# Will this change to a Trainium2 kernel pass its check?

The kernel runs 3 model parts in a row (gemma, jetmoe, whisper) on the 8 cores of one Trainium2 chip. It is written with Tile and Bass and kept as a source tree under src/, which a build step joins into one file. The check builds it, runs it in the instruction-level simulator with the race detector on, and compares the outputs with a reference. The source before the change passes.

## The change

~~~diff
--- a/src/schedule.py
+++ b/src/schedule.py
@@ -1,6 +1,6 @@
 from src.common.handover import in_place, to_everyone
 from src.common.order import Warm, look_back
-from src.gemma.config import NT
+from src.gemma.config import NG, NT
 from src.gemma.order_attention import attention_half
 from src.gemma.down import output_columns, store as store_gemma
 from src.gemma.plan import place_output
@@ -19,30 +19,30 @@
     background, before_x, cross_half, first_norm, first_residual, mlp_half as whisper_mlp, queries, self_attention,
 )
 from src.whisper.plan import open_exchange, place_first, place_late, place_middle, place_small, place_x
-def early_pieces(j, end, window=1):
+def early_pieces(j, end, parts=1):
     first = len(j.ring.slots)
     add_slots(j, end)
-    load_ring(j, first, end, window=window, parts=4)
+    load_ring(j, first, end, window=2, parts=parts)
 def gemma(g, j):
     attention_half(g)
     place_gates(j)
     load_gates(j)
     first_units(g)
     other_units(g, 1)
-    j.pieces = weight_pieces(j.ins)
-    place_ring(j)
-    early_pieces(j, 2)
     other_units(g, 2)
 def gemma_to_jetmoe(g, j):
     place_output(g)
     j.x = in_place(g.out_all, D_JETMOE)
+    j.pieces = weight_pieces(j.ins)
+    place_ring(j)
+    look_back(g.nc, [g.hid[NT - 1, NG - 1]])
     early_pieces(j, 3)
     down_tile(g, 0)
     first_part(j)
-    early_pieces(j, 5, window=8)
+    early_pieces(j, 5)
     down_tile(g, 1)
     second_part(j)
-    early_pieces(j, EARLY)
+    early_pieces(j, EARLY, parts=4)
     down_tile(g, 2)
     third_part(j)
     down_tile(g, 3, lambda: fourth_part(j))
~~~

## Review

The change moves the JetMoE weight ring from gemma to gemma_to_jetmoe and adds a look_back on g.hid. What does src/schedule.py hold around these functions, and in what order are they called?

~~~text
$ cat -n src/schedule.py | sed -n '1,80p'
1	from src.common.handover import in_place, to_everyone
2	from src.common.order import Warm, look_back
3	from src.gemma.config import NT
4	from src.gemma.order_attention import attention_half
5	from src.gemma.down import output_columns, store as store_gemma
6	from src.gemma.plan import place_output
7	from src.gemma.order_mlp import down_tile, end as end_gemma, first_units, last_share, other_units
8	from src.jetmoe.combine import store, sum_batch
9	from src.jetmoe.config import D as D_JETMOE, EARLY, LAST, OWN, RING, TB, batch_columns
10	from src.jetmoe.loads import load_gates, load_ring, weight_pieces
11	from src.jetmoe.order import (
12	    begin_start, end, fall_back, first_part, fourth_part, gather, last_rows, last_sums, last_tiles, load_counts,
13	    projections, rows, second_part, shared_tile, third_part, turn_half,
14	)
15	from src.jetmoe.plan import add_slots, place_gates, place_last_bank, place_ring
16	from src.whisper.config import D as D_WHISPER
17	from src.whisper.loads import load_first
18	from src.whisper.order import (
19	    background, before_x, cross_half, first_norm, first_residual, mlp_half as whisper_mlp, queries, self_attention,
20	)
21	from src.whisper.plan import open_exchange, place_first, place_late, place_middle, place_small, place_x
22	def early_pieces(j, end, window=1):
23	    first = len(j.ring.slots)
24	    add_slots(j, end)
25	    load_ring(j, first, end, window=window, parts=4)
26	def gemma(g, j):
27	    attention_half(g)
28	    place_gates(j)
29	    load_gates(j)
30	    first_units(g)
31	    other_units(g, 1)
32	    j.pieces = weight_pieces(j.ins)
33	    place_ring(j)
34	    early_pieces(j, 2)
35	    other_units(g, 2)
36	def gemma_to_jetmoe(g, j):
37	    place_output(g)
38	    j.x = in_place(g.out_all, D_JETMOE)
39	    early_pieces(j, 3)
40	    down_tile(g, 0)
41	    first_part(j)
42	    early_pieces(j, 5, window=8)
43	    down_tile(g, 1)
44	    second_part(j)
45	    early_pieces(j, EARLY)
46	    down_tile(g, 2)
47	    third_part(j)
48	    down_tile(g, 3, lambda: fourth_part(j))
49	    begin_start(j)
50	    turn_half(j, 0, 0)
51	    last_share(g)
52	    gather(j, 0)
53	    output_columns(g, 2)
54	    turn_half(j, 0, 1)
55	    gather(j, 1)
56	    turn_half(j, 1, 0)
57	    output_columns(g, 3)
58	    place_last_bank(j)
59	    turn_half(j, 1, 1)
60	    shared_tile(j, 0)
61	    gather(j, 2)
62	    turn_half(j, 2, 0)
63	    shared_tile(j, 1)
64	    turn_half(j, 2, 1)
65	    load_counts(j)
66	    end_gemma(g)
67	def jetmoe(g, j, w):
68	    store_gemma(g, range(NT - 1))
69	    look_back(g.nc, [g.out_all[NT - 1]])
70	    add_slots(j, RING)
71	    load_ring(j, EARLY, RING)
72	    store_gemma(g, [NT - 1])
73	    last_tiles(j)
74	    g.map.free("rows")
75	    j.map.free("hidden")
76	    fall_back(j)
77	    j.map.free("keep", "temp")
78	    load_ring(j, RING, None)
79	    place_x(w)
80	    projections(j, w.x_landing)
~~~

The change touches place_ring, add_slots, load_ring, look_back and weight_pieces. Where is each of these defined and used in src/?

~~~text
$ grep -rnE 'place_ring|add_slots|load_ring|look_back|weight_pieces|EARLY|\.ring\b|class Warm' src
src/jetmoe/down.py:31:        piece = k.ring.take(k.nc.tensor, 2 * N_PIECES + n)
src/jetmoe/down.py:72:    slots = k.ring.holding(2 * N_PIECES, 2 * N_PIECES + len(DOWN))
src/jetmoe/config.py:30:EARLY = 7
src/jetmoe/plan.py:2:from src.common.ring import Ring
src/jetmoe/plan.py:31:def place_ring(k):
src/jetmoe/plan.py:32:    k.ring = Ring(k.sems, RING)
src/jetmoe/plan.py:33:def add_slots(k, end):
src/jetmoe/plan.py:34:    for n in range(len(k.ring.slots), end):
src/jetmoe/plan.py:35:        k.ring.slots.append(k.map.tile(f"slot{n}", f"slot{n}", [P, PIECE]))
src/jetmoe/routed.py:1:from src.common.ring import Blocks, Signals
src/jetmoe/routed.py:15:        self.freed = k.ring.freed
src/jetmoe/routed.py:28:        self.blocks = Blocks(k.ring, k.nc.tensor, phase * N_PIECES, N_PIECES, BLOCKS_PER_PIECE)
src/jetmoe/routed.py:69:    slots = k.ring.holding(0, N_PIECES)
src/jetmoe/routed.py:81:    slots = k.ring.holding(N_PIECES, 2 * N_PIECES)
src/jetmoe/loads.py:17:def load_ring(k, first, end, **how):
src/jetmoe/loads.py:18:    k.stream.section(f"ring{first}", [k.ring.feed(first, k.pieces[first:end], **how)])
src/jetmoe/loads.py:23:def weight_pieces(ins):
src/whisper/order.py:1:from src.common.order import Background, look_back
src/whisper/order.py:147:    look_back(k.nc, [k.x_landing, *k.w_qkv, *k.w_ck, *k.mem[:4], k.w_oO, k.w_oC, k.rowsB, k.rowsO, k.b_up])
src/schedule.py:2:from src.common.order import Warm, look_back
src/schedule.py:9:from src.jetmoe.config import D as D_JETMOE, EARLY, LAST, OWN, RING, TB, batch_columns
src/schedule.py:10:from src.jetmoe.loads import load_gates, load_ring, weight_pieces
src/schedule.py:15:from src.jetmoe.plan import add_slots, place_gates, place_last_bank, place_ring
src/schedule.py:23:    first = len(j.ring.slots)
src/schedule.py:24:    add_slots(j, end)
src/schedule.py:25:    load_ring(j, first, end, window=window, parts=4)
src/schedule.py:32:    j.pieces = weight_pieces(j.ins)
src/schedule.py:33:    place_ring(j)
src/schedule.py:45:    early_pieces(j, EARLY)
src/schedule.py:69:    look_back(g.nc, [g.out_all[NT - 1]])
src/schedule.py:70:    add_slots(j, RING)
src/schedule.py:71:    load_ring(j, EARLY, RING)
src/schedule.py:78:    load_ring(j, RING, None)
src/common/order.py:17:def look_back(nc, tiles):
src/common/order.py:24:class Warm:
src/common/ring.py:10:        return self.ring.holding(self.first, self.first + len(self.sources))
src/common/ring.py:12:        ring = self.ring
src/common/ring.py:59:        self.ring, self.engine, self.first, self.per_piece = ring, engine, first, per_piece
src/common/ring.py:64:            self.pieces.append(self.ring.take(self.engine, self.first + len(self.pieces)))
src/common/ring.py:69:        return [] if self.left[i] else [self.ring.freed]
~~~

The order is gemma, then gemma_to_jetmoe; slots 0 to 1 were loaded between other_units(g, 1) and other_units(g, 2), and now come after place_output. How does Ring feed pieces, count increments, and use window and parts?

~~~text
$ cat -n src/common/ring.py | sed -n '1,80p'
1	from dataclasses import dataclass
2	@dataclass
3	class Feed:
4	    ring: "Ring"
5	    first: int
6	    sources: list
7	    window: int = None
8	    parts: int = 1
9	    def listed(self):
10	        return self.ring.holding(self.first, self.first + len(self.sources))
11	    def load(self, sync):
12	        ring = self.ring
13	        for i, (src, shape) in enumerate(self.sources, self.first):
14	            if i >= ring.count:
15	                sync.wait_ge(ring.freed, i - ring.count + 1)
16	            size = 1
17	            for extent in shape:
18	                size *= extent
19	            dst = ring.slots[i % ring.count][:, 0:size]
20	            if len(shape) == 2:
21	                dst = dst.rearrange("p (a d) -> p a d", a=shape[0])
22	            step = dst.shape[1] // self.parts
23	            for at in range(0, dst.shape[1], step):
24	                if self.window and len(ring.dues) >= self.window:
25	                    sync.wait_ge(*ring.dues[-self.window])
26	                sem = ring.due(i)
27	                sync.dma_start(out=dst[:, at : at + step], in_=src[:, at : at + step]).then_inc(sem, 16)
28	class Ring:
29	    def __init__(self, sems, count):
30	        self.count, self.slots = count, []
31	        self.fed = sems.many("fed", count)
32	        self.freed = sems.one("freed")
33	        self.counts = [0] * count
34	        self.dues = []
35	        self.complete = {}
36	    def holding(self, first, end):
37	        return [self.slots[i % self.count] for i in range(first, min(end, first + self.count))]
38	    def feed(self, first, sources, window=None, parts=1):
39	        return Feed(self, first, sources, window, parts)
40	    def due(self, i):
41	        n = i % self.count
42	        self.counts[n] += 16
43	        self.complete[i] = self.fed[n], self.counts[n]
44	        self.dues.append(self.complete[i])
45	        return self.fed[n]
46	    def take(self, engine, i):
47	        engine.wait_ge(*self.complete[i])
48	        return self.slots[i % self.count]
49	class Signals:
50	    def __init__(self):
51	        self.owed = []
52	    def __call__(self, instruction, *sems):
53	        queue = [*self.owed, *sems]
54	        if queue:
55	            instruction.then_inc(queue[0], 1)
56	        self.owed = queue[1:]
57	class Blocks:
58	    def __init__(self, ring, engine, first, count, per_piece):
59	        self.ring, self.engine, self.first, self.per_piece = ring, engine, first, per_piece
60	        self.left, self.pieces = [per_piece] * count, []
61	    def at(self, n, width):
62	        i, at = divmod(n, self.per_piece)
63	        while len(self.pieces) <= i:
64	            self.pieces.append(self.ring.take(self.engine, self.first + len(self.pieces)))
65	        return self.pieces[i][:, at * width : (at + 1) * width]
66	    def used(self, n):
67	        i = n // self.per_piece
68	        self.left[i] -= 1
69	        return [] if self.left[i] else [self.ring.freed]
~~~

src/common/ring.py lines 23 to 27 give each part of a piece 16 on one semaphore fed[n]; with parts 4 and window 2 the third part waits for 16 while the second is in flight. Hazards so far: that wait, bytes of slot0 and slot1, and the hid tile. add_slots allocates slot tiles from k.map, as line 35 of src/jetmoe/plan.py shows. In which lines of src/ are the slot names, the gemma tile hid and the gemma place_output set?

~~~text
$ grep -rnE '"slot|slot\{|slot[0-9]|\.hid =|g\.hid|k\.hid\b.*=|def place_output|class Stream|class Space|def section|def behind' src
src/jetmoe/order.py:96:    k.map.free(*(f"slot{i}" for i in range(RING)), "sg", "hs_all")
src/jetmoe/plan.py:35:        k.ring.slots.append(k.map.tile(f"slot{n}", f"slot{n}", [P, PIECE]))
src/jetmoe/plan.py:43:    k.slot_rstd = m.tile("rows", "slot_rstd", [P, CAP], F32)
src/jetmoe/plan.py:61:    k.hid = k.map.tile("routed", "hid", [P, NF, CAP])
src/whisper/mlp.py:28:            out=k.hid[:, m, :], in_=k.pre[:, m, :], func=AF.Gelu_apprx_tanh, bias=k.upGB[:, m, 1:2], scale=1.0
src/whisper/mlp.py:66:            dn[b][:, j - lo, :], lhsT=k.w_down[:, m, j::NK], rhs=k.hid[:, m, :], start=m == 0 and j == lo,
src/whisper/plan.py:82:    k.hid = m.tile("late2", "hid", [P, NM, T])
src/gemma/order_mlp.py:9:    k.hid = {}
src/gemma/order_mlp.py:37:    k.ex_hid = k.net.open(k.hid.values(), sends=12, lanes=5)
src/gemma/plan.py:69:def place_output(k):
src/common/arena.py:37:class Space:
src/common/stream.py:22:class Stream:
src/common/stream.py:35:    def section(self, name, loads, after=None, window=None):
src/common/stream.py:60:    def behind(self, pieces, earlier):
src/common/plan.py:36:    return {f"slot{i}": span for i, span in enumerate(spans)}
src/common/plan.py:68:    "w_mid": _on("slot5", 0, 18432),
src/common/plan.py:69:    "w_up": _on("slot7", 0, 18432),
src/common/plan.py:70:    "w_down": _on("slot3", 0, 18432),
src/common/plan.py:71:    "memT": _on("slot9", 0, 16384),
src/common/plan.py:73:    "land": _on("slot0", 0, 16384),
src/common/plan.py:74:    "small": _on("slot2", 0, 8192),
src/common/steps.py:12:    def behind(*waits):
~~~

The search listed the slot names at line 36 and memory spans at lines 68 to 74 of src/common/plan.py. Who else lies on slot0 to slot6?

~~~text
$ cat -n src/common/plan.py | sed -n '1,80p'
1	SBUF_BYTES = 212_832
2	BANK_BYTES = 2048
3	N_BANKS = 8
4	def _stack(base, sizes):
5	    spans = {}
6	    for name, size in sizes.items():
7	        spans[name] = (base, size)
8	        base += size
9	    return spans
10	def _end(spans, name):
11	    return sum(spans[name])
12	_GEMMA = _stack(
13	    0,
14	    {
15	        "hid0": 18432,
16	        "hid1": 18432,
17	        "hid2": 18432,
18	        "hid3": 18432,
19	        "wo": 9216,
20	        "h2": 18432,
21	        "wr": 9216,
22	        "w0": 24576,
23	        "w1": 24576,
24	        "w2": 24576,
25	        "work": 22400,
26	        "keep": 4288,
27	        "gates": 256,
28	    },
29	)
30	_ALL = {"const": (_end(_GEMMA, "gates"), 1568)}
31	_GEMMA["w1_down"] = (_GEMMA["w1"][0], 8064)
32	_GEMMA["rows"] = (_GEMMA["w2"][0], 18432)
33	_GEMMA["mine"] = (_end(_GEMMA, "rows"), 4736)
34	def _slots(*places):
35	    spans = [(_GEMMA[name][0] + offset + 8192 * i, 8192) for name, offset, count in places for i in range(count)]
36	    return {f"slot{i}": span for i, span in enumerate(spans)}
37	_JETMOE = {
38	    **_slots(("w1", 8064, 2), ("wr", 0, 1), ("hid0", 0, 2), ("hid1", 0, 2), ("hid2", 0, 2), ("hid3", 0, 2)),
39	    "shared": (_GEMMA["work"][0], 16896),
40	    "early": (_GEMMA["work"][0] + 16896, 5504),
41	    "gates": _GEMMA["gates"],
42	    "route": (_GEMMA["h2"][0], 4512),
43	    "hidden": (_GEMMA["h2"][0], 3200),
44	    "zeros": (_GEMMA["wr"][0] + 8192, 1024),
45	    "hs_all": (_GEMMA["hid3"][0] + 16384, 11264),
46	    "arrive": (_GEMMA["h2"][0], 8192),
47	    "near": (_GEMMA["h2"][0] + 8192, 10240),
48	    "xT": (_GEMMA["w0"][0], 16384),
49	    "routed": (_GEMMA["w0"][0], 16384),
50	    "rows": (_GEMMA["w0"][0] + 16384, 16256),
51	    "sg": (_GEMMA["rows"][0], 14784),
52	    "temp": (_GEMMA["mine"][0], 3584),
53	    "keep": _GEMMA["keep"],
54	    "send": (_GEMMA["work"][0], 8192),
55	    "dense_a": (_GEMMA["hid3"][0] + 16384, 11264),
56	    "dense_b": (_GEMMA["rows"][0], 11264),
57	    "dense_w": (_GEMMA["h2"][0], 18432),
58	}
59	def _on(name, offset, size):
60	    return (_JETMOE[name][0] + offset, size)
61	_WHISPER = {
62	    "x": (_end(_JETMOE, "temp"), 2560),
63	    "load1": _on("sg", 0, 18432),
64	    "load2": _on("hs_all", 0, 11264),
65	    "load3": _on("shared", 8192, 8704),
66	    "keep": _on("keep", 0, 4288),
67	    "temp": _on("temp", 0, 3584),
68	    "w_mid": _on("slot5", 0, 18432),
69	    "w_up": _on("slot7", 0, 18432),
70	    "w_down": _on("slot3", 0, 18432),
71	    "memT": _on("slot9", 0, 16384),
72	    "kv": _on("routed", 0, 16384),
73	    "land": _on("slot0", 0, 16384),
74	    "small": _on("slot2", 0, 8192),
75	    "residual": _on("early", 0, 5504),
76	    "late1": _on("rows", 0, 12288),
77	    "residual2": _on("rows", 12288, 3968),
78	    "late2": _on("arrive", 0, 8192),
79	}
80	PLAN = {"all": _ALL, "gemma": _GEMMA, "jetmoe": _JETMOE, "whisper": _WHISPER}
~~~

The search listed g.hid as a dictionary at line 9 of src/gemma/order_mlp.py, and the exchange ex_hid at line 37. When are its tiles made, and does the key (NT - 1, NG - 1) exist?

~~~text
$ cat -n src/gemma/order_mlp.py | sed -n '1,80p'
1	from src.common.order import run
2	from src.gemma.config import NT
3	from src.gemma.down import down, output_columns
4	from src.gemma.loads import load_down, load_gate_up
5	from src.gemma.mlp import gate_up, gate_up_pipeline, send_hidden
6	from src.gemma.oproj import mlp_input, mlp_scale, residual, share
7	from src.gemma.plan import place_hidden
8	def first_units(k):
9	    k.hid = {}
10	    place_hidden(k, range(3))
11	    s0, s1, s2, s3 = (mlp_scale(k, t) for t in range(NT))
12	    u0, u1, u2, u3 = (gate_up(k, 0, t, t) for t in range(NT))
13	    share(k, 3, "y")
14	    share(k, 1, "x")
15	    run(u0, 1)
16	    residual(k, 2)
17	    run(u0, 1)
18	    share(k, 2, "x")
19	    mlp_input(k, 2)
20	    run(s0, 1)
21	    run(u0, 1)
22	    residual(k, 3)
23	    run(s0)
24	    run(u0)
25	    run(u1, 1)
26	    share(k, 3, "x")
27	    mlp_input(k, 3)
28	    run(u1, 1)
29	    run(s1, 1)
30	    run(u1, 1)
31	    run(s1)
32	    run(u1)
33	    run(u2, 3)
34	    run(s2, 1)
35	    place_hidden(k, (3,))
36	    k.ex.settle()
37	    k.ex_hid = k.net.open(k.hid.values(), sends=12, lanes=5)
38	    load_gate_up(k, 2, None)
39	    load_down(k, "wo", 8)
40	    send_hidden(k, 0, 0, 0)
41	    send_hidden(k, 0, 1, 1)
42	    run(u3, 1)
43	    run(s2)
44	    run(u2)
45	    send_hidden(k, 0, 2, 2)
46	    run(u3, 1)
47	    run(s3, 1)
48	    run(u3, 1)
49	    run(s3)
50	    run(u3)
51	    send_hidden(k, 0, 3, 3)
52	def other_units(k, g):
53	    if g == 1:
54	        load_down(k, "w0", 21)
55	    for t in range(NT):
56	        n = NT * g + t
57	        if n >= len(k.hid_mine):
58	            k.ex_hid.release(k.hid_mine[n % len(k.hid_mine)])
59	        gate_up_pipeline(k, g, t, n)
60	        send_hidden(k, g, t, n)
61	    if g == 1:
62	        load_down(k, "w1_down", 7, "w1")
63	def down_tile(k, t, between=None):
64	    steps = down(k, t)
65	    run(steps, 1)
66	    if t:
67	        share(k, t - 1, "z")
68	    if t > 1:
69	        output_columns(k, t - 2)
70	    if between:
71	        between()
72	    run(steps)
73	    if t == 0:
74	        k.ex_hid.settle()
75	        k.ex.settle()
76	        k.map.free("work")
77	    k.map.free(f"hid{t}")
78	    if t == NT - 1:
79	        k.map.free("wo", "w0", "w1_down")
80	def last_share(k):
~~~

The search listed place_output at line 69 of src/gemma/plan.py. Which regions do the gemma tiles take, and what does place_output free?

~~~text
$ cat -n src/gemma/plan.py | sed -n '1,80p'
1	from src.common.arena import Space
2	from src.common.types import F32, N_CORES, P
3	from src.gemma.config import COLS, D, FC, HD, KD, NG, NT, T
4	def place_loads(k):
5	    m: Space = k.map
6	    k.ga_raw = m.tile("work", "ga_raw", [P, KD])
7	    k.rot_raw = m.tile("w1", "rot_raw", [P, 2, NT, P])
8	    k.x = [m.tile("hid0", f"x{t}", [P, D]) for t in range(NT)]
9	    k.wq = m.tile("hid2", "wq", [P, KD, HD])
10	    k.wk = m.tile("hid2", "wk", [P, KD, P])
11	    k.wv = m.tile("hid2", "wv", [P, KD, P])
12	    k.wo = m.tile("wo", "wo", [P, 16, COLS])
13	    k.xs = m.tile("work", "xs", [P, NT, COLS])
14	    k.g2_raw = m.tile("w1", "g2_raw", [1, 2, COLS])
15	    k.gm_raw = m.tile("work", "gm_raw", [P, 2])
16	    k.gr_raw = m.tile("work", "gr_raw", [16, 2])
17	    k.w_all, k.w_rest, k.w_down = {}, {}, []
18	    for name in ("w_gate", "w_up"):
19	        k.w_rest[name] = m.tile("wr", f"{name}_rest", [P, 2, FC])
20	        k.w_all[name, 0] = m.tile("w0", f"{name}0", [P, 16, 384])
21	def place_attention(k):
22	    m = k.map
23	    k.xT = [m.tile("hid1", f"xT{u}", [P, KD, 256]) for u in range(2)]
24	    k.mixT = [m.tile("hid3", f"mixT{t}", [P, N_CORES, 2, P]) for t in range(NT)]
25	    k.cs = m.tile("w1", "cs", [P, 3, T])
26	    k.rot = m.tile("w1", "rot", [P, 2, NT, P])
27	    k.k_mine = [m.tile("w2", f"k_mine{u}", [P, 256]) for u in range(2)]
28	    k.v_mine = [m.tile("w2", f"v_mine{u}", [P, 2, P]) for u in range(2)]
29	    k.k_raw = [m.tile("w1", f"k_raw{u}", [P, 2, 256]) for u in range(2)]
30	    k.kT = [m.tile("w1", f"kT{u}", [P, 2, 256]) for u in range(2)]
31	    k.v = [m.tile("w1", f"v{u}", [P, 2, 2, P]) for u in range(2)]
32	    k.tmp_k = [m.tile("w1", f"tmp_k{i}", [P, 2, 256]) for i in range(2)]
33	    k.tmp_q = [m.tile("w1", f"tmp_q{i}", [P, 2, P]) for i in range(2)]
34	    k.q_raw = [m.tile("w1", f"q_raw{i}", [P, 2, P]) for i in range(2)]
35	    k.qT = [m.tile("w2", f"qT{t}", [P, 2, P]) for t in range(NT)]
36	    k.mix = [m.tile("w2", f"mix{t}", [P, 2, P]) for t in range(NT)]
37	    k.att = [
38	        m.tiles("w2", [(f"th{i}", [P, 384], F32), (f"p{i}", [P, 384]), (f"pT{i}", [P, 384])])
39	        | m.tiles("work", [(f"st{i}", [P, 8], F32)])
40	        for i in range(2)
41	    ]
42	    k.yg = [m.tile("w2", f"yg{t}", [P, COLS], F32) for t in range(NT)]
43	    k.junk = m.tile("keep", "junk", [P, COLS])
44	    k.junk_x = m.tile("w2", "junk_x", [P, D])
45	    k.sx, k.sx_eps, k.ra = (m.tile("work", name, [P, NT], F32) for name in ("sx", "sx_eps", "ra"))
46	def place_mlp(k):
47	    m = k.map
48	    k.h_main = [m.tile("h2", f"h_main{t}", [P, 16, P]) for t in range(NT)]
49	    k.h_rest = [m.tile("h2", f"h_rest{t}", [P, 2, P]) for t in range(NT)]
50	    k.row = {n: m.tile("work", f"row_{n}", [P, P], F32) for n in "yx"}
51	    k.rows = {n: m.tile("work", f"rows_{n}", [P, P], F32) for n in "yx"}
52	    k.mine = [m.tile("keep", f"mine{t}", [P, 8], F32) for t in range(NT)]
53	    k.r = [m.tile("keep", f"roots{t}", [P, 8], F32) for t in range(NT)]
54	    k.x1 = m.tile("keep", "x1_mine", [P, NT, COLS])
55	    k.x1T = [(m.tile("work", f"x1T{t}", [P, 2, P]), m.tile("work", f"x1r{t}", [16, 2, P])) for t in range(NT)]
56	    k.r2 = m.tile("work", "r2", [P, NT, P], F32)
57	    k.diag = m.tile("work", "diag", [P, P], F32)
58	    k.gate = m.tile("work", "gate", [P, 3, P], F32)
59	    k.gelu = [m.tile("work", f"gelu{i}", [P, 3, P]) for i in range(2)]
60	    k.up = [m.tile("work", f"up{i}", [P, 3, P]) for i in range(2)]
61	    k.hid_mine = [m.tile("work", f"hid_mine{i}", [P, 3, P]) for i in range(5)]
62	def open_early(k):
63	    landing = [*k.k_raw, *k.v, *k.mixT, *k.rows.values(), *k.h_main, *k.h_rest]
64	    k.ex = k.net.open(landing, sends=24, lanes=6)
65	def place_hidden(k, tiles):
66	    for t in tiles:
67	        k.map.free(f"hid{t}")
68	        k.hid.update({(t, g): k.map.tile(f"hid{t}", f"hid{t}{g}", [P, N_CORES, 3, P]) for g in range(NG)})
69	def place_output(k):
70	    m = k.map
71	    m.free("h2", "w2", "wr")
72	    k.y2 = [m.tile("mine", f"y2_{i}", [P, COLS], F32) for i in range(2)]
73	    k.row["z"], k.rows["z"] = (m.tile("mine", name, [P, P], F32) for name in ("row_z", "rows_z"))
74	    k.out_all = [m.tile("rows", f"out{t}", [P, N_CORES, COLS]) for t in range(NT)]
75	    k.ex_out = k.net.open([k.rows["z"], *k.out_all], sends=8, lanes=8)
~~~

place_output frees wr before slot2 is made, as before. The rule for a wait with two DMAs in flight on one semaphore is still open. Which docs lines name the report for such a wait?

~~~text
$ grep -rnE 'SemaphoreRace|semaphore race|[Rr]ace detector|same semaphore|intermediate|several DMAs|two DMAs|earlier DMA' docs/trainium-docs
(library or docs, not printed)
~~~

src/common/plan.py line 38 places slot0 and slot1 from w1 + 8064 and slot2 on wr. src/common/arena.py holds Space at line 37. Is an overlap of live tiles refused?

~~~text
$ cat -n src/common/arena.py | sed -n '1,80p'
1	from src.common.plan import BANKS, BANK_BYTES, N_BANKS, PLAN, SBUF_BYTES
2	from src.common.types import BF16, F32, I32
3	_BYTES = {BF16: 2, F32: 4, I32: 4}
4	_ALIGN = 32
5	def bytes_of(shape, dtype):
6	    size = _BYTES[dtype]
7	    for n in shape[1:]:
8	        size *= n
9	    return -(-size // _ALIGN) * _ALIGN
10	class Arena:
11	    def __init__(self, sbuf, psum):
12	        self.sbuf, self.psum = sbuf, psum
13	        self.claims = {}
14	        self.names = set()
15	        self.bank_tiles = 0
16	    def claim(self, layer, region):
17	        key = layer, region
18	        if key not in self.claims:
19	            start, size = PLAN[layer][region]
20	            assert start % _ALIGN == 0 and start + size <= SBUF_BYTES, key
21	            for other, (lo, hi, _) in self.claims.items():
22	                assert start + size <= lo or hi <= start, f"{key} lies on {other}, which is not free"
23	            self.claims[key] = [start, start + size, 0]
24	        return self.claims[key]
25	    def tile(self, layer, region, name, shape, dtype):
26	        claim, size = self.claim(layer, region), bytes_of(shape, dtype)
27	        start, end, used = claim
28	        assert start + used + size <= end, f"{layer} {region}: no room for {name}, {used} + {size} of {end - start}"
29	        assert (layer, name) not in self.names, f"two tiles of {layer} are named {name}"
30	        self.names.add((layer, name))
31	        claim[2] += size
32	        return self.sbuf.tile(list(shape), dtype, name=f"{layer}_{name}", offset=start + used)
33	    def bank(self, layer, bank, shape, dtype, name):
34	        assert 0 <= bank and bank + -(-bytes_of(shape, dtype) // BANK_BYTES) <= N_BANKS
35	        self.bank_tiles += 1
36	        return self.psum.tile(list(shape), dtype, name=f"{layer}_{name}_{self.bank_tiles}", offset=bank * BANK_BYTES)
37	class Space:
38	    def __init__(self, arena, layer):
39	        self.arena, self.layer = arena, layer
40	    def tile(self, region, name, shape, dtype=BF16):
41	        return self.arena.tile(self.layer, region, name, shape, dtype)
42	    def tiles(self, region, specs):
43	        return {name: self.tile(region, name, *spec) for name, *spec in specs}
44	    def free(self, *regions):
45	        for region in regions:
46	            del self.arena.claims[self.layer, region]
47	    def banks(self, what):
48	        return BANKS[self.layer][what]
49	    def bank(self, what, shape, dtype=F32, turn=0):
50	        bank = BANKS[self.layer].get(what, what)
51	        bank = bank[turn % len(bank)] if isinstance(bank, tuple) else bank
52	        return self.arena.bank(self.layer, bank, shape, dtype, what)
~~~

The docs search pointed to 05-dma-engines.md line 152, on two DMAs in flight sharing one semaphore. Claims in src/common/arena.py line 22 refuse overlaps. What does that page say a wait can then pass on?

~~~text
$ cat -n docs/trainium-docs/engines/05-dma-engines.md | sed -n '146,158p'
(library or docs, not printed)
~~~

Line 152 of the DMA page says a wait can pass early when two DMAs in flight share a semaphore. The gate and up weights for group 2 and the down weights are loaded by functions of src/gemma/loads.py. What do they free before slot0 and slot1 are placed?

~~~text
$ cat -n src/gemma/loads.py | sed -n '20,75p'
20	        return Load([k.x[t]], [(k.x[t][:, c : c + 768], rows[:, c : c + 768]) for c in range(0, D, 768)])
21	    ga = whole(k.ga_raw, by_partition(ins["g_a"]))
22	    tables = [(k.rot_raw[:, i], by_tile(ins[name])) for i, name in enumerate(("cos", "sin"))]
23	    small = [(k.g2_raw[:, i], as_row(ins[name])) for i, name in enumerate(("g_a2", "g_m2"))]
24	    small.append((k.gm_raw[:], by_partition(ins["g_m"][0:256])))
25	    small.append((k.gr_raw[:], ins["g_m"][256:288].rearrange("(i j) -> i j", j=2)))
26	    wk, wv, wq = by_row(k.wk, "w_k"), by_row(k.wv, "w_v"), by_row(k.wq, "w_q")
27	    wo = in_steps(k.wo, by_tile(ins["w_o"]), 2)
28	    loads = [x(0), ga, x(1), wk, Load([k.rot_raw], tables), wv, x(2), x(3)]
29	    loads += [Load([k.g2_raw, k.gm_raw, k.gr_raw], small), wq, wo]
30	    names = ("w_gate", "w_up")
31	    loads += [*(main_rows(k, name, 0, 2) for name in names), *(rest(k, name) for name in names)]
32	    k.stream.section("gemma_first", loads, window=(8, 8))
33	def main_rows(k, name, g, step):
34	    w = k.w_all[name, g]
35	    dst = w[:].rearrange("p (R j) c -> p R j c", j=2)
36	    src = k.ins[name].rearrange("(R q) c -> R q c", q=COLS)[:, 0:256, 384 * g : 384 * (g + 1)]
37	    src = src.rearrange("R (p j) c -> p R j c", j=2)
38	    cuts = [(slice(r, r + step), j) for r in range(0, N_CORES, step) for j in range(2)]
39	    return Load([w], [(dst[:, rs, j, :], src[:, rs, j, :]) for rs, j in cuts])
40	def load_gate_up(k, g, after):
41	    k.map.free(f"w{g}")
42	    for name in ("w_gate", "w_up"):
43	        k.w_all[name, g] = k.map.tile(f"w{g}", f"{name}{g}", [P, 16, 384])
44	    k.stream.section(f"gemma_gate_up{g}", [main_rows(k, name, g, 8) for name in ("w_gate", "w_up")], after=after)
45	def load_down(k, region, count, old=None):
46	    k.map.free(old or region)
47	    rows = k.ins["w_down"].rearrange("(n i p) c -> n p i c", p=P, i=2)
48	    loads = []
49	    for _ in range(count):
50	        n = len(k.w_down) // 2
51	        w = k.map.tile(region, f"w_down{n}", [P, 2, COLS])
52	        k.w_down += [w[:, 0, :], w[:, 1, :]]
53	        loads.append(whole(w, rows[n]))
54	    k.stream.section(f"gemma_down{len(k.w_down)}", loads)
~~~

load_down frees w1 before slot0 and slot1 are placed. Does the check report the early wait on fed[5]?

## Verdict

1. The change moves slots 0 and 1 behind place_output and look_back(hid[NT - 1, NG - 1]), loads pieces 0 to 4 with parts=1, and pieces 5 and 6 with parts=4, all with window=2.
2. Bytes: slot0 and slot1 lie at w1 + 8064 and + 16256 (common/plan.py 38), past w1_down; load_down freed w1 earlier. slot2 on wr still follows m.free("h2", "w2", "wr"). The claims assert at arena.py 22 refuses a claim that lies on one not yet freed. Closed.
3. The tile that look_back names, hid[NT - 1, NG - 1], exists: place_hidden makes it (gemma/plan.py 68).
4. Complete counts: take waits for 16 on pieces 0 to 4 and 64 on 5 and 6, the full totals. Closed.
5. Window waits, ring.py 24 to 27: pieces 2 to 6 wait on dues[-2]. With parts=1 each earlier due is alone on its semaphore. In piece 5, part 0 waits for piece 3 and part 1 for piece 4. Part 2 waits fed[5] >= 16, part 0's count, while part 1 is in flight on fed[5]. Part 3 waits for 32 with part 2 in flight; piece 6 repeats this.
6. Before, window=1 let a part start only when the part before it had landed, and window=8 made the parts of pieces 3 and 4 wait on the matching parts of pieces 1 and 2, of which all but part 3 of piece 2 had been waited for before. Nothing guards it now: the DMA page says each DMA's 16 increments can mix, so part 1 can meet the wait for part 0. This weighs most: a semaphore race.

Forecast: semaphore race.

## The check

~~~text
tile_stack_gemma_jetmoe_whisper_b.py: 50 modules, 3237 lines
E   concourse.bass_interp.WorkerRaceCondition: Worker process crashed during simulation: 1 (exit code 1), 3 (exit code 1), 5 (exit code 1), 6 (exit code 1), 8 (exit code 1)
E   Worker 1 raised bass_rust.SemaphoreRace: SP (I-3877) waits for semaphore $176 fed5 >= 16, which can be met by SP (I-3873) (incremented it to 16) and also by SP (I-3875) (incremented it to 32): on hardware the wait may pass after either.
E   (The other workers' errors are in this exception's `raised`, and on stderr.)
1 failed
~~~

## Finding the cause

The check does report it: SP waits for fed5 >= 16, which I-3873 and I-3875 can both meet. Pieces 0 to 4 with parts=1 raised no report in worker 1's message. Does giving pieces 5 and 6 one DMA each, as pieces 0 to 4 have, cure it under window=2?

The message names fed5, the semaphore of ring slot 5, and an SP wait for 16 that I-3873 (to 16) and I-3875 (to 32) can meet. In src/common/ring.py lines 23 to 27, the parts of one piece all increment fed[n], and each part first waits on dues[-window] once the ring has that many dues. The changed call early_pieces(j, EARLY, parts=4) now runs with window=2. Part 2 of piece 5 therefore waits for part 0's 16 while part 1 is in flight on fed[5], and part 1's engines can supply some of those 16. The old window=1 had each part wait for the one just before it, so the count was met by finished DMAs. The change to window=2 together with parts=4 set it off.

~~~diff
--- a/src/schedule.py
+++ b/src/schedule.py
@@ -42,7 +42,7 @@
     early_pieces(j, 5)
     down_tile(g, 1)
     second_part(j)
-    early_pieces(j, EARLY, parts=4)
+    early_pieces(j, EARLY)
     down_tile(g, 2)
     third_part(j)
     down_tile(g, 3, lambda: fourth_part(j))
~~~

The check likely passes: piece 5 waits for piece 3 on fed[3] and piece 6 for piece 4 on fed[4], each with one DMA on its semaphore, and take then waits for 16. Two pieces stay in flight, as the change wanted. The unread body of the hid wait remains a small risk.

~~~text
tile_stack_gemma_jetmoe_whisper_b.py: 50 modules, 3237 lines
Relative error of output 0 in the simulator: 7.878e-03
Relative error of output 1 in the simulator: 8.921e-03
Relative error of output 2 in the simulator: 1.002e-02
1 passed
~~~

## Why

In src/common/ring.py every part of a piece increments the same semaphore fed[n], and with a window it first waits on dues[-window] once that many dues exist. With parts=4 and window=2, part 2 of piece 5 waits for fed5 >= 16, part 0's count, after part 1 has been issued. The check raised SemaphoreRace: I-3873 (to 16) and I-3875 (to 32) can both meet that wait. Replacing early_pieces(j, EARLY, parts=4) by early_pieces(j, EARLY), one DMA per piece under the same window=2, passed. That run also removed the split of piece 6, so it does not isolate piece 5.

To carry away: in these runs a window wait in the ring failed when the next increment of its semaphore had been issued before any wait for its count, and held when that count had been waited for first or no further increment had been issued.

Read before the verdict: src/schedule.py:1-80, src/common/ring.py:1-80, src/common/plan.py:1-80, src/gemma/order_mlp.py:1-80, src/gemma/plan.py:1-80, src/common/arena.py:1-80, docs/trainium-docs/engines/05-dma-engines.md:146-158, src/gemma/loads.py:20-75.
